# Will this change to a Trainium2 kernel pass its check?

The kernel runs 3 model parts in a row (w2v, aftf, olmo1) on the 8 cores of one Trainium2 chip. It is written with Tile and Bass and kept as a source tree under src/, which a build step joins into one file. The check builds it, runs it in the instruction-level simulator with the race detector on, and compares the outputs with a reference. The source before the change passes.

## The change

~~~diff
--- a/src/aftf/mix.py
+++ b/src/aftf/mix.py
@@ -24,12 +24,13 @@
     for r in range(4):
         step = nc.tensor.matmul(K.A.bank(bank)[:, 128 * r : 512], lhsT=src[:, r, :], rhs=K.A["nearT"][:, columns(r)], start=r == 0, stop=r == 3, skip_group_check=True)
     return s.pe.tick(step)
-def run(K):
+def run(K, loads=()):
     nc, a = K.nc, K.A
     vec, m = a["vec2"], a["negmax"]
     heT, hvT, sig, heN, hvN, rden = (a[n] for n in ("heT", "hvT", "sig", "heN", "hvN", "rden"))
     with section(K, "mix") as s:
         k, full = project(K, s, 0, "wk2", a["bkrow"][:, :])
+        K.stream.put(K, s, loads, full)
         s.dve.wait(full)
         top = s.dve.tick(nc.vector.tensor_reduce(out=m[:, 4:5], in_=k, axis=AX.X, op=ALU.max, negate=True))
         s.act.wait(top)
@@ -43,14 +44,13 @@
         gate = s.act.tick(nc.scalar.activation(out=sig[:, :], in_=q, func=ACTF.Sigmoid, bias=vec[:, BQ : BQ + 1], scale=1.0))
         hv = flip(K, s, a.half(0)[:, 0:512], hvT, hvN, both)
         s.dve.wait(weigh(K, s, 4, heN, he))
-        part = s.dve.tick(nc.vector.reciprocal(rden[:, :], a.bank(4)))
+        s.dve.wait(s.dve.tick(nc.vector.reciprocal(rden[:, :], a.bank(4))), gate)
+        part = s.dve.tick(nc.vector.tensor_tensor(out=rden[:, :], in0=rden[:, :], in1=sig[:, :], op=ALU.mult))
         s.dve.wait(weigh(K, s, 5, hvN, hv), part)
-        part = s.dve.tick(nc.vector.tensor_tensor(out=rden[:, :], in0=rden[:, :], in1=a.bank(5), op=ALU.mult))
-        s.dve.wait(part, gate)
         dst = a["mix2_s"][:, :, :].rearrange("p s (h i) -> p h s i", h=2)
         for h in range(2):
             two = lambda t: t[:, 256 * h : 256 * h + 256].rearrange("p (s i) -> p s i", i=32)
-            step = nc.vector.tensor_tensor(out=dst[:, h], in0=two(rden), in1=two(sig), op=ALU.mult)
+            step = nc.vector.tensor_tensor(out=dst[:, h], in0=two(rden), in1=two(a.bank(5)), op=ALU.mult)
         s.dve.tick(step)
         s.last(s.pe, a["x1_d"], a["wk2"], a["wv2"], a["wq2"], a["bkrow"], a["ones"], a["ident"], a["nearT"])
         s.last(s.dve, heT, hvT, sig, heN, hvN, rden, a["mix2_s"], vec, m, *a.pair[0:3])
--- a/src/common/exchange.py
+++ b/src/common/exchange.py
@@ -10,16 +10,19 @@
         K.round = (cc, iter(cc.sems))
         yield
         assert next(K.round[1], None) is None, "the round has transfers left"
-def send(K, dst, src, **how):
+def send(K, dst, src, later, **how):
     cc, sems = K.round
     arrived = next(sems)
     with K.nc.named_scope("send_" + src.tensor.name):
         inc = cc.remote_dma_broadcast_einops(dst, src, remote_sem=arrived, **how)
+        if later:
+            return lambda: cc.wait_inc(arrived, inc, acquire=[dst], block_collective=True)
         cc.wait_inc(arrived, inc, acquire=[dst])
-def gather(K, dst, src):
-    send(K, dst, src, repeat="R p c -> S p R c")
-def scatter(K, dst, src):
-    send(K, dst, src, rearrange="R p S c -> S p R c")
+def gather(K, dst, src, later=False):
+    flat = src if len(src.shape) == 2 else src.rearrange("p k t -> p (k t)")
+    return send(K, dst, flat, later, repeat="R p c -> S p R c")
+def scatter(K, dst, src, later=False):
+    return send(K, dst, src, later, rearrange="R p S c -> S p R c")
 def to_root(K, dst, parts):
     cc, sems = K.round
     arrived = next(sems)
--- a/src/common/mlp.py
+++ b/src/common/mlp.py
@@ -49,7 +49,7 @@
     with section(K, f"mlp_{p.hid}_{len(ups)}{len(downs)}") as s:
         banks = Banks(K, s)
         if beside:
-            beside.into(s)
+            beside.into(s, (4,))
         for other, steps in ((None, up(K, s, p, banks, ups)), (beside, down(K, s, p, banks, downs))):
             for _ in steps:
                 if banks.i == 1:
--- a/src/common/project.py
+++ b/src/common/project.py
@@ -1,6 +1,6 @@
 from src.common import norms
 from src.common.section import section
-from src.common.types import ALU
+from src.common.types import ACTF, ALU
 def matmuls(K, p):
     nc, a, T = K.nc, K.A, p.T
     mix, w = a[p.mix], a[p.w]
@@ -28,16 +28,23 @@
         s.last(s.pool, x, a[p.scratch], a["power"], a[p.after])
 def columns(K, p):
     nc, a, T = K.nc, K.A, p.T
-    z, h, vec, ps = a[p.z], a[p.h], a[p.vec], a.half(p.bank + 2)
+    z, h, vec = a[p.z], a[p.h], a[p.vec]
     with section(K, "columns_" + p.h) as s:
-        for k in range(8):
-            x = z[p.at : p.at + T, :].rearrange("p (f k) -> p f k", k=8)[:, :, k]
-            step = nc.tensor.transpose(ps[:, T * k : T * k + T], x, a["ident"][p.at : p.at + T, p.at : p.at + T])
-        s.dve.wait(s.pe.tick(step))
-        for k in range(8):
-            s1, s2 = vec[:, p.gain + k : p.gain + k + 1], vec[:, p.bias + k : p.bias + k + 1]
-            step = nc.vector.tensor_scalar(out=h[:, k, :], in0=ps[:, T * k : T * k + T], scalar1=s1, scalar2=s2, op0=ALU.mult, op1=ALU.add)
-        s.dve.tick(step)
+        for half, clock in enumerate((s.dve, s.act)):
+            ps = a.half(p.bank + 2 + half)
+            for k in range(4):
+                x = z[p.at : p.at + T, :].rearrange("p (f k) -> p f k", k=8)[:, :, 4 * half + k]
+                step = nc.tensor.transpose(ps[:, T * k : T * k + T], x, a["ident"][p.at : p.at + T, p.at : p.at + T])
+            clock.wait(s.pe.tick(step))
+            for k in range(4):
+                c = 4 * half + k
+                g, b = vec[:, p.gain + c : p.gain + c + 1], vec[:, p.bias + c : p.bias + c + 1]
+                out, in_ = h[:, c, :], ps[:, T * k : T * k + T]
+                if half:
+                    step = nc.scalar.activation(out=out, in_=in_, func=ACTF.Identity, bias=b, scale=g)
+                else:
+                    step = nc.vector.tensor_scalar(out=out, in0=in_, scalar1=g, scalar2=b, op0=ALU.mult, op1=ALU.add)
+            clock.tick(step)
+            s.last(clock, h, vec, a.pair[p.bank // 2 + 1])
         s.last(s.pe, z, a["ident"])
-        s.last(s.dve, h, vec, a.pair[p.bank // 2 + 1])
 
--- a/src/common/stream.py
+++ b/src/common/stream.py
@@ -1,5 +1,5 @@
 from src.common.section import section, whole
-RING = 4
+RING = 8
 class Stream:
     def __init__(self, tc):
         self.ring = [tc.alloc_semaphore(f"load{i}") for i in range(RING)]
--- a/src/olmo1/gateup.py
+++ b/src/olmo1/gateup.py
@@ -1,6 +1,6 @@
 from src.common.section import section
 from src.common.types import ACTF, ALU
-def quarter(K, q):
+def quarter(K, q, loads=()):
     nc, a = K.nc, K.A
     z, hid = a["z3_d"], a[f"hid3_s{q}"]
     names = (f"gate{q}", f"upw{q}")
@@ -12,6 +12,8 @@
                     lhsT = a[w][:, c // 8, c % 8, 128 * j : 128 * j + 128]
                     step = nc.tensor.matmul(ps[:, i, 0:256], lhsT=lhsT, rhs=z[:, :, 32 * c : 32 * c + 32], start=c == 0, stop=c == 15)
                 full = s.pe.tick(step)
+                if s.pe.n == 1:
+                    K.stream.put(K, s, loads, full)
                 if i == 0:
                     s.act.wait(full)
                     ready = s.act.tick(nc.scalar.activation(out=sg[:, :], in_=ps[:, 0, 0:256], func=ACTF.Silu))
--- a/src/olmo1/plan.py
+++ b/src/olmo1/plan.py
@@ -1,11 +1,11 @@
 from src.common.types import BF16, F32
 KB = 1024
-GATE_AT = (0, 46, 86, 70)
-DOWN_AT = (26, 34, 181, 143)
+GATE_AT = (0, 46, 86, 26)
+DOWN_AT = (70, 78, 181, 143)
 PLAN = {
-    **{f"gate{i}": (GATE_AT[i] * KB, (128, 2, 8, 256), BF16, (2, 2, 12, 13)[i], 16) for i in range(4)},
-    **{f"upw{i}": (GATE_AT[i] * KB + 8 * KB, (128, 2, 8, 256), BF16, (2, 2, 12, 13)[i], 16) for i in range(4)},
-    **{f"dn{i}": (DOWN_AT[i] * KB, (128, 8, 2, 256), BF16, (15, 15, 14, 14)[i], 17) for i in range(4)},
+    **{f"gate{i}": (GATE_AT[i] * KB, (128, 2, 8, 256), BF16, (2, 2, 12, 15)[i], 16) for i in range(4)},
+    **{f"upw{i}": (GATE_AT[i] * KB + 8 * KB, (128, 2, 8, 256), BF16, (2, 2, 12, 15)[i], 16) for i in range(4)},
+    **{f"dn{i}": (DOWN_AT[i] * KB, (128, 8, 2, 256), BF16, (13, 13, 14, 14)[i], 17) for i in range(4)},
     "z3_s": (67 * KB, (128, 16, 32), BF16, 15, 16),
     "z3_d": (135 * KB, (128, 8, 512), BF16, 11, 16),
     "sel": (44 * KB, (32, 224), BF16, 14, 17),
--- a/src/schedule.py
+++ b/src/schedule.py
@@ -25,21 +25,17 @@
     A, B, (C, D), P = GROUP["A"], GROUP["B"], aftf_groups.STRIPES, aftf_groups.PROJECT
     load_(K, "first", load.first(K))
     load.vectors(K)
-    load.biases(K)
-    load_(K, "heads", aftf_load.positions(K) + load.heads(K))
+    load_(K, "heads", load.heads(K) + aftf_load.positions(K) + load.kept(K))
     consts.make(K)
-    with exchange.round_of(K, 7, "h0_d0", "h0_d1", "mixA_d", "mixB_d", "hA_d", "pA_d0", "pA_d1"):
-        w2v_enter.run(K, 0)
+    with exchange.round_of(K, 6, "h0_1", "mixA_d", "mixB_d", "hA_d", "pA_d0", "pA_d1"):
         load.cast(K, 0, 16)
-        for b in range(2):
-            project.columns(K, w2v_enter.COLUMNS[b])
-            gather_rows(K, f"h0_d{b}", f"h0_s{b}")
-            if b == 0:
-                w2v_enter.run(K, 1)
+        w2v_enter.run(K)
+        gather(K, "h0_1", "h0_s")
+        load.biases(K)
         load.cast(K, 16, 39)
+        qkv.run(K, 0)
+        near.run(K)
         load.residual(K)
-        near.run(K)
-        qkv.run(K, 0)
         qkv.run(K, 1, load.second(K) + aftf_load.early(K))
         aftf_load.vectors(K)
         olmo1_load.vectors(K)
@@ -51,14 +47,14 @@
         project.matmuls(K, A)
         project.norm(K, A)
         project.columns(K, A)
-        gather_rows(K, "hA_d", "hA_s")
-        attend.steps(K, both, 5)
+        gather(K, "hA_d", "hA_s")
+        attend.steps(K, both, 6)
         mlp.run(K, A, range(4), loads=olmo1_load.gate_up(K, 0) + olmo1_load.gate_up(K, 1))
         mlp.run(K, A, downs=range(4), beside=both)
+        scatter(K, "mixB_d", "mixB_s")
         scatter(K, "pA_d0", "pA_s0")
         mlp.run(K, A, downs=range(4, 8))
         scatter(K, "pA_d1", "pA_s1")
-        scatter(K, "mixB_d", "mixB_s")
         aftf_load.cast(K)
         olmo1_load.cast(K)
     with exchange.round_of(K, 5, "x1_d", "hB_d", "mix2_d", "h2_d0", "h2_d1"):
@@ -66,12 +62,12 @@
         enter.run(K, a["yA"])
         project.matmuls(K, B)
         project.columns(K, aftf_groups.ENTER)
-        gather_rows(K, "x1_d", "x1_s")
+        x1 = gather(K, "x1_d", "x1_s", later=True)
         project.norm(K, B)
         project.columns(K, B)
-        gather_rows(K, "hB_d", "hB_s")
-        load_(K, "aftf_late", aftf_load.late(K))
-        mix.run(K)
+        x1()
+        gather(K, "hB_d", "hB_s")
+        mix.run(K, aftf_load.late(K))
         scatter(K, "mix2_d", "mix2_s")
         mlp.run(K, B, range(3))
         project.matmuls(K, P)
@@ -79,10 +75,10 @@
         mlp.run(K, B, (3,))
         for p in (C, D):
             project.columns(K, p)
-            gather_rows(K, p.hd, p.h)
+            gather(K, p.hd, p.h)
         mlp.run(K, B, downs=(0, 1, 2, 3))
     with exchange.round_of(K, 8, "y0_root", "p2_0_d0", "p2_0_d1", "p2_1_d0", "p2_1_d1", "pB_d0", "pB_d1", "z3_d"):
-        mlp.run(K, C, range(4), range(4), loads=olmo1_load.gate_up(K, 3))
+        mlp.run(K, C, range(4), range(4), loads=olmo1_load.down(K, 0) + olmo1_load.down(K, 1))
         scatter(K, "p2_0_d0", "p2_0_s0")
         mlp.run(K, C, downs=range(4, 8))
         scatter(K, "p2_0_d1", "p2_0_s1")
@@ -91,25 +87,24 @@
         olmo1_enter.run(K, a["y2"])
         mlp.run(K, B, downs=(4, 5))
         olmo1_enter.columns(K)
-        exchange.gather(K, a["z3_d"][:, :, :], a["z3_s"][:, :, :].rearrange("p c t -> p (c t)"))
+        z3 = gather(K, "z3_d", "z3_s", later=True)
         mlp.run(K, B, downs=(6, 7))
-        scatter(K, "pB_d0", "pB_s0")
-        scatter(K, "pB_d1", "pB_s1")
-        mlp.run(K, D, downs=range(8), loads=olmo1_load.gate_up(K, 2))
-        scatter(K, "p2_1_d0", "p2_1_s0")
-        scatter(K, "p2_1_d1", "p2_1_s1")
+        mlp.run(K, D, downs=range(8))
+        z3()
+        for name in ("pB_{}0", "pB_{}1", "p2_1_{}0", "p2_1_{}1"):
+            scatter(K, name.format("d"), name.format("s"))
+        gateup.quarter(K, 0, olmo1_load.gate_up(K, 2) + olmo1_load.gate_up(K, 3))
         stores.send_stripes(K, a["y0_root"], w2v.A.stripes, a["yA"])
-        gateup.quarter(K, 0)
         finish.run(K, B)
         finish.run(K, D)
     with exchange.round_of(K, 9, "y0_root", "y1_root", "res3", "hid3_d0", "hid3_d1", "hid3_d2", "hid3_d3", "y2_root0", "y2_root1"):
         scatter(K, "res3", "y2c")
         down.selector(K)
-        load_(K, "olmo1_4", olmo1_load.down(K, 0) + olmo1_load.down(K, 1) + olmo1_load.down(K, 2) + olmo1_load.down(K, 3))
+        load_(K, "olmo1_4", olmo1_load.down(K, 2) + olmo1_load.down(K, 3))
         for q in range(4):
             if q:
                 gateup.quarter(K, q)
-            exchange.gather(K, a[f"hid3_d{q}"][:, :, :], a[f"hid3_s{q}"][:, :, :].rearrange("p j t -> p (j t)"))
+            gather(K, f"hid3_d{q}", f"hid3_s{q}")
             if q == 1:
                 stores.send_stripes(K, a["y0_root"], w2v.B.stripes, a["yB"])
                 stores.send_stripes(K, a["y1_root"], ((0, 1), (256, 1)), a["y2"])
@@ -120,8 +115,8 @@
             stores.send_columns(K, a[f"y2_root{i}"], a[f"y3_{i}"])
     for i in range(2):
         stores.store(K, 2, a[f"y2_root{i}"], 128 * i)
-def gather_rows(K, dst, src):
-    exchange.gather(K, K.A[dst][:, :, :], K.A[src][:, :, :].rearrange("p k t -> p (k t)"))
+def gather(K, dst, src, later=False):
+    return exchange.gather(K, K.A[dst][:, :, :], K.A[src][:, :, :], later)
 def scatter(K, dst, src):
     exchange.scatter(K, K.A[dst][:, :, :], K.A[src][:, :, :])
 
--- a/src/w2v/attend.py
+++ b/src/w2v/attend.py
@@ -15,19 +15,21 @@
         self.K, self.s, self.i = K, None, 0
         self.todo = [u for g in groups for b in range(2) for u in units(g, b)]
         self.exps, self.scaled, self.flipped, self.copied, self.mixed = [], [], [], [], []
-    def into(self, s):
-        self.s = s
-        return self
+    def into(self, s, flips):
+        assert len(self.flipped) == len(self.copied) or self.flipped[-1][1] in flips, "transposes wait in a bank that is given up"
+        self.s, self.flips = s, flips
     def ends(self, i):
         return 0 <= i < len(self.todo) and (i + 1 == len(self.todo) or self.todo[i + 1][:2] != self.todo[i][:2])
     def step(self):
         K, s, i, n = self.K, self.s, self.i, len(self.todo)
         if 0 <= i - 4 < n:
-            self.copied.append(copy(K, s, self.todo[i - 4], i - 4, self.flipped[i - 4]))
+            self.copied.append(copy(K, s, self.todo[i - 4], i - 4, *self.flipped[i - 4]))
         if i < n:
-            self.exps.append(weigh(K, s, self.todo[i], i, self.exps[-2:-1], self.flipped[i - 4 : i - 3]))
+            self.exps.append(weigh(K, s, self.todo[i], i, self.exps[-2:-1], [m for m, _ in self.flipped[i - 4 : i - 3]]))
         if 0 <= i - 3 < n:
-            self.flipped.append(flip(K, s, i - 3, self.scaled[i - 3], self.copied[-1:]))
+            n_free = len(self.flips) - 1
+            bank = self.flips[(i - 3) % len(self.flips)]
+            self.flipped.append(flip(K, s, i - 3, bank, self.scaled[i - 3], self.copied[-1 - n_free : -n_free or None]))
         if 0 <= i - 1 < n:
             self.scaled.append(scale(K, s, i - 1, self.exps[i - 1]))
         if self.ends(i - 4):
@@ -59,23 +61,23 @@
     s.dve.wait(s.dve.tick(nc.vector.reciprocal(st[:, 2:3], st[:, 1:2])))
     s.last(s.dve, p, att)
     return s.dve.tick(nc.vector.tensor_scalar(out=p[:, :], in0=p[:, :], scalar1=st[:, 2:3], scalar2=None, op0=ALU.mult))
-def flip(K, s, i, ready, bank_free):
-    nc, p, ps = K.nc, K.A[f"p{i % 4}"], K.A.half(4)
+def flip(K, s, i, bank, ready, bank_free):
+    nc, p, ps = K.nc, K.A[f"p{i % 4}"], K.A.half(bank)
     s.pe.wait(ready, *bank_free)
     for r in range(5):
         step = nc.tensor.transpose(ps[:, 128 * r : 128 * r + 128], p[:, 128 * r : 128 * r + 128], K.A["ident"][:, :])
-    s.last(s.pe, p, K.A["ident"], K.A.pair[2])
-    return s.pe.tick(step)
-def copy(K, s, unit, i, ready):
+    s.last(s.pe, p, K.A["ident"], K.A.pair[bank // 2])
+    return s.pe.tick(step), bank
+def copy(K, s, unit, i, ready, bank):
     nc, a = K.nc, K.A
     _, b, e, _, c = unit
-    cols = a.half(4)[:, 0:640].rearrange("p (r t) -> p r t", r=5)
+    cols = a.half(bank)[:, 0:640].rearrange("p (r t) -> p r t", r=5)
     clock, put = (s.dve, nc.vector.tensor_copy) if i % 4 == 3 else (s.act, nc.scalar.copy)
     clock.wait(ready)
     for e1 in (0, 1) if e is None else (e,):
         pT, n = a[f"pT{2 * b + e1}"], 64 if e is None else 128
         step = put(pT[:, :, c : c + n], cols[:, :, 64 * e1 : 64 * e1 + 64] if e is None else cols)
-        s.last(clock, pT, a.pair[2])
+        s.last(clock, pT, a.pair[bank // 2])
     return clock.tick(step)
 def mix(K, s, g, b, ready, bank_free):
     nc, a, n = K.nc, K.A, g.spans[b][1]
@@ -93,7 +95,7 @@
     return s.dve.tick(step)
 def steps(K, attend, n):
     with section(K, f"attend{attend.i}") as s:
-        attend.into(s)
+        attend.into(s, (4, 6))
         for _ in range(n):
             attend.step()
 
--- a/src/w2v/enter.py
+++ b/src/w2v/enter.py
@@ -1,16 +1,61 @@
-from types import SimpleNamespace
 from src.common import norms
 from src.common.section import section
-from src.w2v.config import EPS
+from src.common.types import ACTF, ALU
+from src.w2v.config import BLOCK, EPS
 from src.w2v.load import BA, GA
-COLUMNS = [SimpleNamespace(T=80, at=0, z=f"xe{b}", h=f"h0_s{b}", vec="vec1", gain=GA, bias=BA, bank=2 * b) for b in range(2)]
-def run(K, b):
+TILES, ROWS = 5, 80
+def run(K):
     nc, a = K.nc, K.A
-    x, sc = a[f"xe{b}"], a["st1"][0:80, b, :]
-    with section(K, f"enter_w2v{b}") as s:
-        ready = norms.mean_var(s, nc, sc, norms.stats(s, nc, x, sc))
-        s.dve.wait(norms.rstd(s, nc, sc, EPS, a["power"][0:80, 0:1], ready))
-        s.dve.tick(norms.normalize(nc, x[:, :], x[:, :], sc))
-        s.last(s.dve, x, a["st1"])
-        s.last(s.pool, a["power"])
+    with section(K, "enter_w2v") as s:
+        seen = [stats(K, s, t) for t in range(2)]
+        rows = norms.stats(s, nc, a["xe1"], a["st1"][0:ROWS, TILES, :])
+        z = [normalize(K, s, t, seen[t]) for t in range(2)]
+        seen.append(stats(K, s, 2))
+        row_columns(K, s, rows, lambda: seen.append(stats(K, s, 3)))
+        seen.append(stats(K, s, 4))
+        z += [normalize(K, s, t, seen[t]) for t in range(2, TILES)]
+        flip(K, s, z)
+        s.last(s.pe, a["ident"], a["xe1"], *(a[f"xt{t}"] for t in range(TILES)))
+        s.last(s.pool, a["st1"], a["power"])
+        for e in (s.act, s.dve):
+            s.last(e, a["h0_0"], a["h0_s"], a["vec1"], a["st1"], a.pair[0], a.pair[1])
+def stats(K, s, t):
+    return norms.stats(s, K.nc, K.A[f"xt{t}"], K.A["st1"][:, t, :])
+def normalize(K, s, t, ready):
+    nc, x, sc = K.nc, K.A[f"xt{t}"][:, :], K.A["st1"][:, t, :]
+    ready = norms.rstd(s, nc, sc, EPS, K.A["power"][:, 0:1], norms.mean_var(s, nc, sc, ready))
+    s.act.wait(norms.shift(s, nc, sc, ready))
+    return s.act.tick(nc.scalar.activation(out=x, in_=x, func=ACTF.Identity, bias=sc[:, 14:15], scale=sc[:, 1:2]))
+def empty(K, s, clock, out, in_, k, full):
+    nc, vec = K.nc, K.A["vec1"]
+    g, b = vec[:, GA + k : GA + k + 1], vec[:, BA + k : BA + k + 1]
+    clock.wait(full)
+    if clock is s.act:
+        return s.act.tick(nc.scalar.activation(out=out, in_=in_, func=ACTF.Identity, bias=b, scale=g))
+    return s.dve.tick(nc.vector.tensor_scalar(out=out, in0=in_, scalar1=g, scalar2=b, op0=ALU.mult, op1=ALU.add))
+def row_columns(K, s, ready, between):
+    nc, a, sc = K.nc, K.A, K.A["st1"][0:ROWS, TILES, :]
+    x = a["xe1"]
+    ready = norms.rstd(s, nc, sc, EPS, a["power"][0:ROWS, 0:1], norms.mean_var(s, nc, sc, ready))
+    s.dve.wait(ready)
+    s.pe.wait(s.dve.tick(norms.normalize(nc, x[:, :], x[:, :], sc)))
+    between()
+    for half, clock in enumerate((s.act, s.dve)):
+        ps = a.half(2 + half)
+        for k in range(4):
+            c = x[:, :].rearrange("p (f k) -> p f k", k=8)[:, :, 4 * half + k]
+            step = nc.tensor.transpose(ps[:, ROWS * k : ROWS * k + ROWS], c, a["ident"][0:ROWS, 0:ROWS])
+        full = s.pe.tick(step)
+        for k in range(4):
+            empty(K, s, clock, a["h0_s"][:, 4 * half + k, :], ps[:, ROWS * k : ROWS * k + ROWS], 4 * half + k, full)
+def flip(K, s, z):
+    nc, a, emptied = K.nc, K.A, []
+    s.pe.wait(*z)
+    for k in range(8):
+        ps = a.half(k % 2)[:, 0:BLOCK]
+        s.pe.wait(*emptied[k - 2 : k - 1])
+        for t in range(TILES):
+            x = a[f"xt{t}"][:, :].rearrange("p (f k) -> p f k", k=8)[:, :, k]
+            step = nc.tensor.transpose(ps[:, 128 * t : 128 * t + 128], x, a["ident"][:, :])
+        emptied.append(empty(K, s, (s.act, s.dve)[k % 2], a["h0_0"][:, k, :], ps, k, s.pe.tick(step)))
 
--- a/src/w2v/load.py
+++ b/src/w2v/load.py
@@ -4,15 +4,16 @@
 from src.w2v.config import A, B, rows
 GA, BA, BQ, BK, BV, GM, BM, BUP = 0, 8, 16, 17, 18, 19, 27, 35
 def first(K):
-    x, out = K.ins["w2v_x"], []
-    for b in range(2):
-        t = K.A[f"xe{b}"]
-        out.append((t, t[0:64, :], x[bass.ds(K.rank * 64 + 640 * b, 64), :]))
-        out.append((t, t[64:80, :], x[bass.ds(K.rank * 16 + 640 * b + 512, 16), :]))
+    x, xe, xt = K.ins["w2v_x"], K.A["xe1"], [K.A[f"xt{t}"] for t in range(5)]
+    tiles = [(xt[t], xt[t][:, :], x[128 * t : 128 * t + 128, :]) for t in range(5)]
+    rest = [(xe, xe[0:64, :], x[bass.ds(K.rank * 64 + 640, 64), :]), (xe, xe[64:80, :], x[bass.ds(K.rank * 16 + 1152, 16), :])]
+    return tiles[:2] + rest + tiles[2:]
+def kept(K):
+    out = []
     for g in (A, B):
         t = K.A[f"x{g.name}b"]
         for h, (start, step) in enumerate(g.stripes):
-            out.append((t, t[32 * h : 32 * h + 32, :], rows(x, start, step, K.rank * 32, 32)))
+            out.append((t, t[32 * h : 32 * h + 32, :], rows(K.ins["w2v_x"], start, step, K.rank * 32, 32)))
     return out
 def heads(K):
     return [folded(K, f"w{n}1", "w2v_w_" + n) for n in "vkq"]
--- a/src/w2v/plan.py
+++ b/src/w2v/plan.py
@@ -1,9 +1,11 @@
 from src.common.types import BF16, F32
 KB = 1024
 PLAN = {
-    **{f"xe{b}": ((46 + 2 * b) * KB, (80, 1024), BF16, 0, 0) for b in range(2)},
-    **{f"h0_s{b}": (50 * KB + 1280 * b, (128, 8, 80), BF16, 0, 1) for b in range(2)},
-    **{f"h0_d{b}": (10 * KB * b, (128, 8, 640), BF16, 0, 1) for b in range(2)},
+    **{f"xt{t}": ((46 + 2 * t) * KB, (128, 1024), BF16, 0, 0) for t in range(5)},
+    "xe1": (56 * KB, (80, 1024), BF16, 0, 0),
+    "h0_s": (58 * KB, (128, 8, 80), BF16, 0, 1),
+    "h0_0": (0, (128, 8, 640), BF16, 0, 1),
+    "h0_1": (10 * KB, (128, 8, 640), BF16, 0, 1),
     "wq1": (121 * KB, (128, 8, 128), BF16, 0, 1),
     "wk1": (123 * KB, (128, 8, 128), BF16, 0, 1),
     "wv1": (125 * KB, (128, 8, 128), BF16, 0, 1),
@@ -44,7 +46,7 @@
     "vec1": (197 * KB, (128, 40), F32, 0, 13),
     "bo1": (66 * KB, (96, 1024), BF16, 0, 1),
     "bd1": (68 * KB, (96, 1024), BF16, 0, 13),
-    "st1": (62 * KB + 512, (128, 2, 16), F32, 0, 1),
+    "st1": (62 * KB + 512, (128, 6, 16), F32, 0, 1),
     "stg1": (197 * KB + 768, (128, 2, 16), F32, 4, 13),
     "att1": (63 * KB, (128, 20, 4), F32, 2, 6),
     "zg": (64 * KB, (96, 1024), BF16, 4, 7),
--- a/src/w2v/qkv.py
+++ b/src/w2v/qkv.py
@@ -2,30 +2,33 @@
 from src.common.types import ACTF, ALU
 from src.w2v.config import BLOCK
 from src.w2v.load import BK, BQ, BV
-def parts(h, k):
+def parts(K, b, k):
+    h = K.A[f"h0_{b}"]
+    if b == 0:
+        return h[:, k, 0:512], h[:, k, 512:640]
     return h[:, :, 80 * k : 80 * k + 64], h[:, :, 80 * k + 64 : 80 * k + 80]
 def run(K, b, loads=()):
     nc, a = K.nc, K.A
-    h, vec, kT, v = a[f"h0_d{b}"], a["vec1"], a["kT"], a["v"]
+    vec, kT, v = a["vec1"], a["kT"], a["v"]
     with section(K, f"qkv{b}") as s:
-        vT = biased(K, s, a["vT"], 0, a.pair[0], BV, s.pe.tick(columns(K, a.pair[0], "wv1", h)))
+        vT = biased(K, s, a["vT"], 0, a.pair[0], BV, s.pe.tick(columns(K, a.pair[0], "wv1", b)))
         K.stream.put(K, s, loads, vT)
-        biased(K, s, kT, BLOCK * b, a.pair[1], BK, s.pe.tick(columns(K, a.pair[1], "wk1", h)))
-        queries(K, s, b, s.pe.tick(columns(K, a.pair[2], "wq1", h)))
+        biased(K, s, kT, BLOCK * b, a.pair[1], BK, s.pe.tick(columns(K, a.pair[1], "wk1", b)))
+        queries(K, s, b, s.pe.tick(columns(K, a.pair[2], "wq1", b)))
         s.pe.wait(vT)
         ps = a.half(6)[:, 0:640]
         for t in range(5):
             step = nc.tensor.transpose(ps[:, 128 * t : 128 * t + 128], a["vT"][:, 128 * t : 128 * t + 128], a["ident"][:, :])
         s.act.wait(s.pe.tick(step))
         s.act.tick(nc.scalar.copy(v[:, 5 * b : 5 * b + 5, :], ps.rearrange("p (t f) -> p t f", t=5)))
-        s.last(s.pe, h, a["wk1"], a["wq1"], a["wv1"], a["vT"], a["ident"])
+        s.last(s.pe, a[f"h0_{b}"], a["wk1"], a["wq1"], a["wv1"], a["vT"], a["ident"])
         s.last(s.act, kT, v, vec, a.pair[0], a.pair[1], a.pair[3])
         s.last(s.dve, a["qA"], a["qB"], vec, a.pair[2])
-def columns(K, ps, w, h):
+def columns(K, ps, w, b):
     nc, a = K.nc, K.A
     for half, n in ((0, 512), (1, 128)):
         for k in range(8):
-            step = nc.tensor.matmul(ps[:, half, 0:n], lhsT=a[w][:, k, :], rhs=parts(h, k)[half], start=k == 0, stop=k == 7)
+            step = nc.tensor.matmul(ps[:, half, 0:n], lhsT=a[w][:, k, :], rhs=parts(K, b, k)[half], start=k == 0, stop=k == 7)
     return step
 def biased(K, s, out, c0, ps, bias, full):
     s.act.wait(full)
~~~

## Review

The change moves tiles in the plans, splits transposes over banks and engines, and delays some waits of broadcasts. The order of all sections in src/schedule.py decides which tiles live together. What order of loads, gathers, sections and rounds does the unchanged schedule hold?

~~~text
$ cat -n src/schedule.py | sed -n '1,80p'
1	from src.aftf import enter, mix, near
2	from src.aftf import groups as aftf_groups
3	from src.aftf import load as aftf_load
4	from src.aftf import plan as aftf_plan
5	from src.common import arena, consts, exchange, finish, mlp, project, stores
6	from src.common.context import Kernel
7	from src.olmo1 import down, gateup
8	from src.olmo1 import enter as olmo1_enter
9	from src.olmo1 import load as olmo1_load
10	from src.olmo1 import plan as olmo1_plan
11	from src.w2v import attend, load, qkv
12	from src.w2v import enter as w2v_enter
13	from src.w2v import config as w2v
14	from src.w2v import plan as w2v_plan
15	from src.w2v.groups import GROUP
16	PLAN = {**consts.PLAN, **w2v_plan.PLAN, **aftf_plan.PLAN, **olmo1_plan.PLAN}
17	def run(tc, ins, outs):
18	    nc = tc.nc
19	    with nc.sbuf_tensor("arena", [128, arena.SIZE // 4], arena.F32) as slab:
20	        K = Kernel(tc, ins, outs, arena.Arena(nc, slab, PLAN))
21	        with tc.manual_schedule():
22	            stages(K)
23	def stages(K):
24	    a, load_ = K.A, K.stream.issue
25	    A, B, (C, D), P = GROUP["A"], GROUP["B"], aftf_groups.STRIPES, aftf_groups.PROJECT
26	    load_(K, "first", load.first(K))
27	    load.vectors(K)
28	    load.biases(K)
29	    load_(K, "heads", aftf_load.positions(K) + load.heads(K))
30	    consts.make(K)
31	    with exchange.round_of(K, 7, "h0_d0", "h0_d1", "mixA_d", "mixB_d", "hA_d", "pA_d0", "pA_d1"):
32	        w2v_enter.run(K, 0)
33	        load.cast(K, 0, 16)
34	        for b in range(2):
35	            project.columns(K, w2v_enter.COLUMNS[b])
36	            gather_rows(K, f"h0_d{b}", f"h0_s{b}")
37	            if b == 0:
38	                w2v_enter.run(K, 1)
39	        load.cast(K, 16, 39)
40	        load.residual(K)
41	        near.run(K)
42	        qkv.run(K, 0)
43	        qkv.run(K, 1, load.second(K) + aftf_load.early(K))
44	        aftf_load.vectors(K)
45	        olmo1_load.vectors(K)
46	        aftf_load.biases(K)
47	        both = attend.Attend(K, (w2v.A, w2v.B))
48	        attend.steps(K, both, 12)
49	        scatter(K, "mixA_d", "mixA_s")
50	        attend.steps(K, both, 4)
51	        project.matmuls(K, A)
52	        project.norm(K, A)
53	        project.columns(K, A)
54	        gather_rows(K, "hA_d", "hA_s")
55	        attend.steps(K, both, 5)
56	        mlp.run(K, A, range(4), loads=olmo1_load.gate_up(K, 0) + olmo1_load.gate_up(K, 1))
57	        mlp.run(K, A, downs=range(4), beside=both)
58	        scatter(K, "pA_d0", "pA_s0")
59	        mlp.run(K, A, downs=range(4, 8))
60	        scatter(K, "pA_d1", "pA_s1")
61	        scatter(K, "mixB_d", "mixB_s")
62	        aftf_load.cast(K)
63	        olmo1_load.cast(K)
64	    with exchange.round_of(K, 5, "x1_d", "hB_d", "mix2_d", "h2_d0", "h2_d1"):
65	        finish.run(K, A)
66	        enter.run(K, a["yA"])
67	        project.matmuls(K, B)
68	        project.columns(K, aftf_groups.ENTER)
69	        gather_rows(K, "x1_d", "x1_s")
70	        project.norm(K, B)
71	        project.columns(K, B)
72	        gather_rows(K, "hB_d", "hB_s")
73	        load_(K, "aftf_late", aftf_load.late(K))
74	        mix.run(K)
75	        scatter(K, "mix2_d", "mix2_s")
76	        mlp.run(K, B, range(3))
77	        project.matmuls(K, P)
78	        project.norm(K, P)
79	        mlp.run(K, B, (3,))
80	        for p in (C, D):
~~~

The remaining lines of the same file hold the last rounds. Which calls close rounds three and four?

~~~text
$ cat -n src/schedule.py | sed -n '80,126p'
80	        for p in (C, D):
81	            project.columns(K, p)
82	            gather_rows(K, p.hd, p.h)
83	        mlp.run(K, B, downs=(0, 1, 2, 3))
84	    with exchange.round_of(K, 8, "y0_root", "p2_0_d0", "p2_0_d1", "p2_1_d0", "p2_1_d1", "pB_d0", "pB_d1", "z3_d"):
85	        mlp.run(K, C, range(4), range(4), loads=olmo1_load.gate_up(K, 3))
86	        scatter(K, "p2_0_d0", "p2_0_s0")
87	        mlp.run(K, C, downs=range(4, 8))
88	        scatter(K, "p2_0_d1", "p2_0_s1")
89	        mlp.run(K, D, range(4))
90	        finish.run(K, C)
91	        olmo1_enter.run(K, a["y2"])
92	        mlp.run(K, B, downs=(4, 5))
93	        olmo1_enter.columns(K)
94	        exchange.gather(K, a["z3_d"][:, :, :], a["z3_s"][:, :, :].rearrange("p c t -> p (c t)"))
95	        mlp.run(K, B, downs=(6, 7))
96	        scatter(K, "pB_d0", "pB_s0")
97	        scatter(K, "pB_d1", "pB_s1")
98	        mlp.run(K, D, downs=range(8), loads=olmo1_load.gate_up(K, 2))
99	        scatter(K, "p2_1_d0", "p2_1_s0")
100	        scatter(K, "p2_1_d1", "p2_1_s1")
101	        stores.send_stripes(K, a["y0_root"], w2v.A.stripes, a["yA"])
102	        gateup.quarter(K, 0)
103	        finish.run(K, B)
104	        finish.run(K, D)
105	    with exchange.round_of(K, 9, "y0_root", "y1_root", "res3", "hid3_d0", "hid3_d1", "hid3_d2", "hid3_d3", "y2_root0", "y2_root1"):
106	        scatter(K, "res3", "y2c")
107	        down.selector(K)
108	        load_(K, "olmo1_4", olmo1_load.down(K, 0) + olmo1_load.down(K, 1) + olmo1_load.down(K, 2) + olmo1_load.down(K, 3))
109	        for q in range(4):
110	            if q:
111	                gateup.quarter(K, q)
112	            exchange.gather(K, a[f"hid3_d{q}"][:, :, :], a[f"hid3_s{q}"][:, :, :].rearrange("p j t -> p (j t)"))
113	            if q == 1:
114	                stores.send_stripes(K, a["y0_root"], w2v.B.stripes, a["yB"])
115	                stores.send_stripes(K, a["y1_root"], ((0, 1), (256, 1)), a["y2"])
116	        stores.store(K, 0, a["y0_root"])
117	        stores.store(K, 1, a["y1_root"])
118	        for i in range(2):
119	            down.run(K, i)
120	            stores.send_columns(K, a[f"y2_root{i}"], a[f"y3_{i}"])
121	    for i in range(2):
122	        stores.store(K, 2, a[f"y2_root{i}"], 128 * i)
123	def gather_rows(K, dst, src):
124	    exchange.gather(K, K.A[dst][:, :, :], K.A[src][:, :, :].rearrange("p k t -> p (k t)"))
125	def scatter(K, dst, src):
126	    exchange.scatter(K, K.A[dst][:, :, :], K.A[src][:, :, :])
~~~

Those lines showed rounds three and four in full; in round three the scatters come in the order p2_0_s, pB_s, p2_1_s, and then send_stripes sends yA into y0_root. Next comes the exchange. How does a round claim semaphores and tiles, and what does wait_inc acquire?

~~~text
$ cat -n src/common/exchange.py | sed -n '1,37p'
1	from contextlib import contextmanager
2	from concourse import mybir
3	from concourse.replica_groups import get_cc_xor_peer_info
4	from src.common.section import whole
5	from src.common.types import CORES, GROUPS
6	@contextmanager
7	def round_of(K, transfers, *filled):
8	    outs = [whole(K.A[n]) for n in filled]
9	    with K.tc.collective(replica_groups=GROUPS, shared_outs=outs, sems=transfers) as cc:
10	        K.round = (cc, iter(cc.sems))
11	        yield
12	        assert next(K.round[1], None) is None, "the round has transfers left"
13	def send(K, dst, src, **how):
14	    cc, sems = K.round
15	    arrived = next(sems)
16	    with K.nc.named_scope("send_" + src.tensor.name):
17	        inc = cc.remote_dma_broadcast_einops(dst, src, remote_sem=arrived, **how)
18	        cc.wait_inc(arrived, inc, acquire=[dst])
19	def gather(K, dst, src):
20	    send(K, dst, src, repeat="R p c -> S p R c")
21	def scatter(K, dst, src):
22	    send(K, dst, src, rearrange="R p S c -> S p R c")
23	def to_root(K, dst, parts):
24	    cc, sems = K.round
25	    arrived = next(sems)
26	    for place, src in parts(0):
27	        K.nc.gpsimd.dma_start(out=place, in_=src)
28	    for arm in K.tc.SwitchCoreId([mybir.EngineType.Pool], n=128):
29	        rank = arm.logical % CORES
30	        if rank:
31	            peer = get_cc_xor_peer_info(arm.logical, rank)
32	            for place, src in parts(rank):
33	                cc.remote_dma(place, src, remote_sem=arrived, pid=peer.peer_pid, routing_id=peer.peer_routing_id, dma_engine_mask=peer.peer_dma_mask)
34	        else:
35	            masks = [get_cc_xor_peer_info(arm.logical + r, r).peer_dma_mask for r in range(1, CORES)]
36	            cc.wait_entry_barrier(synchronizes=[whole(dst)])
37	            cc.wait_inc(arrived, len(parts(0)) * sum(m.bit_count() for m in masks), acquire=[whole(dst)])
~~~

Line 9 showed the round opening a collective whose shared_outs are the whole filled tiles, line 15 one semaphore per transfer, and line 18 passing acquire=[dst]. Where does the arena place tiles, and what declares their phases?

~~~text
$ cat -n src/common/arena.py | sed -n '1,28p'
1	from src.common.types import BF16, F32
2	SIZE = 207 * 1024
3	PAIRS = 4
4	def width(shape, dtype):
5	    n = 4 if dtype == F32 else 2
6	    for d in shape[1:]:
7	        n *= d
8	    return n
9	def check(plan):
10	    rows = [(o, o + width(s, t), a, b, n) for n, (o, s, t, a, b) in plan.items()]
11	    for i, (lo, hi, a, b, n) in enumerate(rows):
12	        assert hi <= SIZE and lo % 32 == 0, f"{n} ends at {hi}"
13	        for lo2, hi2, a2, b2, n2 in rows[:i]:
14	            assert hi <= lo2 or hi2 <= lo or b < a2 or b2 < a, f"{n} and {n2} share bytes in stages {max(a, a2)}..{min(b, b2)}"
15	class Arena:
16	    def __init__(self, nc, slab, plan):
17	        check(plan)
18	        base = nc.lookup_mloc(slab).addr
19	        self.t = {n: nc.alloc_sbuf_tensor_at(n, list(s), t, offset=base + o) for n, (o, s, t, _, _) in plan.items()}
20	        for name, shape in (("y0_root", [1280, 1024]), ("y1_root", [512, 1024]), ("y2_root0", [128, 2048]), ("y2_root1", [128, 2048])):
21	            self.t[name] = nc.dram_tensor(name, shape, BF16)
22	        self.pair = [nc.alloc_psum_tensor(f"pair{i}", [128, 2, 512], F32) for i in range(PAIRS)]
23	    def __getitem__(self, name):
24	        return self.t[name]
25	    def bank(self, i):
26	        return self.pair[i // 2][:, i % 2, :]
27	    def half(self, i):
28	        return self.pair[i // 2][:, i % 2, :].bitcast(BF16)
~~~

The arena asserted at line 14 that no two plan rows overlap in bytes and stages. Which tiles and stages does the w2v plan place at the bytes the change reuses?

~~~text
$ cat -n src/w2v/plan.py | sed -n '1,51p'
1	from src.common.types import BF16, F32
2	KB = 1024
3	PLAN = {
4	    **{f"xe{b}": ((46 + 2 * b) * KB, (80, 1024), BF16, 0, 0) for b in range(2)},
5	    **{f"h0_s{b}": (50 * KB + 1280 * b, (128, 8, 80), BF16, 0, 1) for b in range(2)},
6	    **{f"h0_d{b}": (10 * KB * b, (128, 8, 640), BF16, 0, 1) for b in range(2)},
7	    "wq1": (121 * KB, (128, 8, 128), BF16, 0, 1),
8	    "wk1": (123 * KB, (128, 8, 128), BF16, 0, 1),
9	    "wv1": (125 * KB, (128, 8, 128), BF16, 0, 1),
10	    "vT": (190 * KB, (128, 640), BF16, 1, 1),
11	    "qA": (135 * KB, (128, 512), BF16, 1, 6),
12	    "qB": (136 * KB, (128, 768), BF16, 1, 6),
13	    "kT": (137 * KB + 512, (128, 1280), BF16, 1, 6),
14	    "v": (140 * KB, (128, 10, 128), BF16, 1, 6),
15	    "p0": (142 * KB + 512, (128, 640), BF16, 2, 6),
16	    "p1": (142 * KB + 1792, (128, 640), BF16, 2, 6),
17	    "p2": (142 * KB + 3072, (128, 640), BF16, 2, 6),
18	    "p3": (142 * KB + 4352, (128, 640), BF16, 2, 6),
19	    **{f"pT{i}": ((181 * KB, 147 * KB + 512)[i // 2] + 4480 * (i % 2), (128, 5, 448), BF16, 2, 6) for i in range(4)},
20	    "wo1": (70 * KB, (128, 8, 1024), BF16, 0, 7),
21	    "wup1": (86 * KB, (128, 8, 512), BF16, 0, 9),
22	    "wdn1": (94 * KB, (128, 4, 1024), BF16, 0, 11),
23	    "xA": (102 * KB, (64, 1024), F32, 0, 8),
24	    "xB": (106 * KB, (96, 1024), F32, 0, 13),
25	    "xAb": (110 * KB, (64, 1024), BF16, 0, 1),
26	    "xBb": (112 * KB, (96, 1024), BF16, 0, 1),
27	    "mixA_s": (114 * KB, (128, 8, 64), BF16, 2, 4),
28	    "mixA_d": (115 * KB, (128, 8, 64), BF16, 0, 4),
29	    "mixB_s": (116 * KB, (128, 8, 96), BF16, 3, 7),
30	    "mixB_d": (117 * KB + 512, (128, 8, 96), BF16, 0, 7),
31	    "hA_s": (121 * KB, (128, 8, 64), BF16, 4, 6),
32	    "hB_s": (122 * KB, (128, 8, 96), BF16, 7, 9),
33	    "hA_d": (127 * KB, (128, 8, 512), BF16, 0, 6),
34	    "hB_d": (143 * KB, (128, 8, 768), BF16, 7, 9),
35	    "hidA": (159 * KB, (128, 4, 512), BF16, 6, 6),
36	    "hidB": (159 * KB, (128, 4, 768), BF16, 9, 11),
37	    **{f"pA_s{h}": (165 * KB + 4096 * h, (128, 8, 256), BF16, 6, 8) for h in range(2)},
38	    **{f"pA_d{h}": (173 * KB + 4096 * h, (128, 8, 256), BF16, 0, 8) for h in range(2)},
39	    **{f"pB_s{h}": (181 * KB + 6144 * h, (128, 8, 384), BF16, 11, 13) for h in range(2)},
40	    **{f"pB_d{h}": (143 * KB + 6144 * h, (128, 8, 384), BF16, 11, 13) for h in range(2)},
41	    "yA": (193 * KB, (64, 1024), BF16, 8, 10),
42	    "yB": (195 * KB, (96, 1024), BF16, 13, 14),
43	    "vec1_b": (199 * KB, (128, 40), BF16, 0, 1),
44	    "vec1": (197 * KB, (128, 40), F32, 0, 13),
45	    "bo1": (66 * KB, (96, 1024), BF16, 0, 1),
46	    "bd1": (68 * KB, (96, 1024), BF16, 0, 13),
47	    "st1": (62 * KB + 512, (128, 2, 16), F32, 0, 1),
48	    "stg1": (197 * KB + 768, (128, 2, 16), F32, 4, 13),
49	    "att1": (63 * KB, (128, 20, 4), F32, 2, 6),
50	    "zg": (64 * KB, (96, 1024), BF16, 4, 7),
51	}
~~~

The w2v plan places wo1 at 70 KB until stage 7 and xe1, h0_s, st1 between 48 and 63 KB. The OLMo plan holds the moved gate, up and down tiles. Which rows of it share the moved bytes and which stages do they carry?

~~~text
$ cat -n src/olmo1/plan.py | sed -n '1,22p'
1	from src.common.types import BF16, F32
2	KB = 1024
3	GATE_AT = (0, 46, 86, 70)
4	DOWN_AT = (26, 34, 181, 143)
5	PLAN = {
6	    **{f"gate{i}": (GATE_AT[i] * KB, (128, 2, 8, 256), BF16, (2, 2, 12, 13)[i], 16) for i in range(4)},
7	    **{f"upw{i}": (GATE_AT[i] * KB + 8 * KB, (128, 2, 8, 256), BF16, (2, 2, 12, 13)[i], 16) for i in range(4)},
8	    **{f"dn{i}": (DOWN_AT[i] * KB, (128, 8, 2, 256), BF16, (15, 15, 14, 14)[i], 17) for i in range(4)},
9	    "z3_s": (67 * KB, (128, 16, 32), BF16, 15, 16),
10	    "z3_d": (135 * KB, (128, 8, 512), BF16, 11, 16),
11	    "sel": (44 * KB, (32, 224), BF16, 14, 17),
12	    "sel_f": (45 * KB, (32, 224), F32, 14, 14),
13	    "res3": (20 * KB, (32, 8, 256), BF16, 16, 17),
14	    **{f"hid3_s{q}": ((62 + q) * KB, (128, 2, 256), BF16, 16, 17) for q in range(4)},
15	    **{f"hid3_d{q}": ((102 + 8 * q) * KB, (128, 8, 512), BF16, 16, 17) for q in range(4)},
16	    "sg0": (193 * KB, (128, 256), F32, 16, 16),
17	    "sg1": (194 * KB, (128, 256), F32, 16, 16),
18	    **{f"y3_{i}": (66 * KB + 512 * i, (128, 256), BF16, 17, 17) for i in range(2)},
19	    "y2c": (16 * KB, (32, 8, 256), BF16, 15, 17),
20	    "vec3": (197 * KB + 320, (128, 16), F32, 0, 15),
21	    "vec3_b": (197 * KB + 384, (128, 16), BF16, 0, 5),
22	}
~~~

In the OLMo plan dn0 and dn1 move to 70 to 86 KB, and gate3 with upw3 to 26 to 42 KB. Attend now flips into banks 4 and 6 across sections. Which banks do its matmuls use, and which mark frees each?

~~~text
$ cat -n src/w2v/attend.py | sed -n '1,80p'
1	from src.common.section import section
2	from src.common.types import ACTF, ALU, AX
3	from src.w2v.config import BLOCK
4	def units(g, b):
5	    q0, n = g.spans[b]
6	    return [(g, b, e, q0 + 128 * i, 128 * i) for i in range(n // 128) for e in range(2)] + [(g, b, None, q0 + n - 64, n - 64)]
7	def pieces(g, b):
8	    q, end = g.spans[b][0], sum(g.spans[b])
9	    while q < end:
10	        stop = min(end, (q // 256 + 1) * 256)
11	        yield q - g.spans[b][0], q // 256, q % 256 // 32, (stop - q) // 32
12	        q = stop
13	class Attend:
14	    def __init__(self, K, groups):
15	        self.K, self.s, self.i = K, None, 0
16	        self.todo = [u for g in groups for b in range(2) for u in units(g, b)]
17	        self.exps, self.scaled, self.flipped, self.copied, self.mixed = [], [], [], [], []
18	    def into(self, s):
19	        self.s = s
20	        return self
21	    def ends(self, i):
22	        return 0 <= i < len(self.todo) and (i + 1 == len(self.todo) or self.todo[i + 1][:2] != self.todo[i][:2])
23	    def step(self):
24	        K, s, i, n = self.K, self.s, self.i, len(self.todo)
25	        if 0 <= i - 4 < n:
26	            self.copied.append(copy(K, s, self.todo[i - 4], i - 4, self.flipped[i - 4]))
27	        if i < n:
28	            self.exps.append(weigh(K, s, self.todo[i], i, self.exps[-2:-1], self.flipped[i - 4 : i - 3]))
29	        if 0 <= i - 3 < n:
30	            self.flipped.append(flip(K, s, i - 3, self.scaled[i - 3], self.copied[-1:]))
31	        if 0 <= i - 1 < n:
32	            self.scaled.append(scale(K, s, i - 1, self.exps[i - 1]))
33	        if self.ends(i - 4):
34	            self.mixed.append(mix(K, s, *self.todo[i - 4][:2], self.copied[-2:], self.mixed[-1:]))
35	        self.i += 1
36	def weigh(K, s, unit, i, pair_free, p_free):
37	    nc, a = K.nc, K.A
38	    g, b, e, q0, _ = unit
39	    q, kT, pair, p, att = a["q" + g.name], a["kT"], a.pair[i % 2], a[f"p{i % 4}"], a["att1"]
40	    st = att[:, i, :]
41	    s.pe.wait(*pair_free)
42	    for half in range(2):
43	        c = BLOCK * b + 320 * half
44	        for e1 in (0, 1) if e is None else (e,):
45	            rows = slice(64 * e1, 64 * e1 + 64)
46	            out, cols = (pair[rows, half, 0:320], slice(q0, q0 + 64)) if e is None else (pair[:, half, 0:320], slice(q0, q0 + 128))
47	            step = nc.tensor.matmul(out, lhsT=q[rows, cols], rhs=kT[rows, c : c + 320], start=True, stop=True)
48	    s.dve.wait(s.pe.tick(step))
49	    top = s.dve.tick(nc.vector.tensor_reduce(out=st[:, 0:1], in_=pair[:, :, 0:320], axis=AX.XY, op=ALU.max, negate=True))
50	    s.act.wait(top, *p_free)
51	    out = p[:, :].rearrange("p (h c) -> p h c", h=2)
52	    s.last(s.pe, q, kT)
53	    s.last(s.act, pair, att, p)
54	    return s.act.tick(nc.scalar.activation(out=out, in_=pair[:, :, 0:320], func=ACTF.Exp, bias=st[:, 0:1], scale=1.0, accum_out=st[:, 1:2]))
55	def scale(K, s, i, ready):
56	    nc, p, att = K.nc, K.A[f"p{i % 4}"], K.A["att1"]
57	    st = att[:, i, :]
58	    s.dve.wait(ready)
59	    s.dve.wait(s.dve.tick(nc.vector.reciprocal(st[:, 2:3], st[:, 1:2])))
60	    s.last(s.dve, p, att)
61	    return s.dve.tick(nc.vector.tensor_scalar(out=p[:, :], in0=p[:, :], scalar1=st[:, 2:3], scalar2=None, op0=ALU.mult))
62	def flip(K, s, i, ready, bank_free):
63	    nc, p, ps = K.nc, K.A[f"p{i % 4}"], K.A.half(4)
64	    s.pe.wait(ready, *bank_free)
65	    for r in range(5):
66	        step = nc.tensor.transpose(ps[:, 128 * r : 128 * r + 128], p[:, 128 * r : 128 * r + 128], K.A["ident"][:, :])
67	    s.last(s.pe, p, K.A["ident"], K.A.pair[2])
68	    return s.pe.tick(step)
69	def copy(K, s, unit, i, ready):
70	    nc, a = K.nc, K.A
71	    _, b, e, _, c = unit
72	    cols = a.half(4)[:, 0:640].rearrange("p (r t) -> p r t", r=5)
73	    clock, put = (s.dve, nc.vector.tensor_copy) if i % 4 == 3 else (s.act, nc.scalar.copy)
74	    clock.wait(ready)
75	    for e1 in (0, 1) if e is None else (e,):
76	        pT, n = a[f"pT{2 * b + e1}"], 64 if e is None else 128
77	        step = put(pT[:, :, c : c + n], cols[:, :, 64 * e1 : 64 * e1 + 64] if e is None else cols)
78	        s.last(clock, pT, a.pair[2])
79	    return clock.tick(step)
80	def mix(K, s, g, b, ready, bank_free):
~~~

Hazards to work: the flip pending between sections in bank 4 or 6, and loads over old weights. Which banks does mlp take?

~~~text
$ cat -n src/common/mlp.py | sed -n '1,58p'
1	from src.common.section import section
2	from src.common.types import ACTF
3	def chunks(T):
4	    n = 8 if 8 * T <= 512 else 4
5	    return [(r, n) for r in range(0, 8, n)]
6	class Banks:
7	    def __init__(self, K, s):
8	        self.K, self.s, self.i, self.emptied = K, s, 0, []
9	    def take(self, n):
10	        self.s.pe.wait(*self.emptied[-2:-1] if self.i > 1 else ())
11	        self.i += 1
12	        return self.K.A.bank(6 + (self.i - 1) % 2)[:, 0:n]
13	    def give(self, mark):
14	        self.emptied.append(mark)
15	        return mark
16	def up(K, s, p, banks, tiles):
17	    nc, a, T = K.nc, K.A, p.T
18	    h, w, hid = a[p.hd], a[p.wup], a[p.hid]
19	    for j in tiles:
20	        for r0, nr in chunks(T):
21	            ps = banks.take(nr * T)
22	            for k in range(8):
23	                cols = h[:, r0 : r0 + nr, T * k : T * k + T]
24	                mm = nc.tensor.matmul(ps, lhsT=w[:, k, 128 * j : 128 * j + 128], rhs=cols, start=k == 0, stop=k == 7)
25	            s.act.wait(s.pe.tick(mm))
26	            b, out = a[p.vec][:, p.bup + j : p.bup + j + 1], hid[:, j, r0 * T : r0 * T + nr * T]
27	            s.last(s.pe, h, w)
28	            s.last(s.act, hid, a[p.vec], a.pair[3])
29	            banks.give(s.act.tick(nc.scalar.activation(out=out, in_=ps, func=ACTF.Gelu_apprx_tanh, bias=b)))
30	            yield
31	def down(K, s, p, banks, tiles):
32	    nc, a, T = K.nc, K.A, p.T
33	    w, hid = a[p.wdn], a[p.hid]
34	    s.pe.wait(*banks.emptied[-1:])
35	    for j in tiles:
36	        for r0, nr in chunks(T):
37	            ps = banks.take(nr * T)
38	            for k in range(4):
39	                mm = nc.tensor.matmul(ps, lhsT=w[:, k, 128 * j : 128 * j + 128], rhs=hid[:, k, r0 * T : r0 * T + nr * T], start=k == 0, stop=k == 3)
40	            e, copy = ((s.dve, nc.vector.tensor_copy), (s.act, nc.scalar.copy))[banks.i % 2]
41	            e.wait(s.pe.tick(mm))
42	            out = a[f"{p.ps}{j // 4}"]
43	            s.last(s.pe, w, hid)
44	            s.last(e, out, a.pair[3])
45	            banks.give(e.tick(copy(out[:, r0 : r0 + nr, T * (j % 4) : T * (j % 4) + T], ps.rearrange("p (s t) -> p s t", t=T))))
46	            yield
47	def run(K, p, ups=(), downs=(), beside=None, loads=()):
48	    a = K.A
49	    with section(K, f"mlp_{p.hid}_{len(ups)}{len(downs)}") as s:
50	        banks = Banks(K, s)
51	        if beside:
52	            beside.into(s)
53	        for other, steps in ((None, up(K, s, p, banks, ups)), (beside, down(K, s, p, banks, downs))):
54	            for _ in steps:
55	                if banks.i == 1:
56	                    K.stream.put(K, s, loads, (s.pe, 1))
57	                if other:
58	                    other.step()
~~~

Line 12 of mlp.py takes bank 6 or 7, so no mlp step touches bank 4, and Attend's into asserts that the pending flip lies in bank 4 there. The schedule diff moves send_stripes of yA behind gateup.quarter 0, and yA lies at 193 KB where the OLMo plan puts sg0 and sg1. Which tiles does quarter 0 write, and when?

~~~text
$ cat -n src/olmo1/gateup.py | sed -n '1,22p'
1	from src.common.section import section
2	from src.common.types import ACTF, ALU
3	def quarter(K, q):
4	    nc, a = K.nc, K.A
5	    z, hid = a["z3_d"], a[f"hid3_s{q}"]
6	    names = (f"gate{q}", f"upw{q}")
7	    with section(K, f"gateup{q}") as s:
8	        for j in range(2):
9	            ps, sg = a.pair[(2 * q + j) % 4], a[f"sg{j}"]
10	            for i, w in enumerate(names):
11	                for c in range(16):
12	                    lhsT = a[w][:, c // 8, c % 8, 128 * j : 128 * j + 128]
13	                    step = nc.tensor.matmul(ps[:, i, 0:256], lhsT=lhsT, rhs=z[:, :, 32 * c : 32 * c + 32], start=c == 0, stop=c == 15)
14	                full = s.pe.tick(step)
15	                if i == 0:
16	                    s.act.wait(full)
17	                    ready = s.act.tick(nc.scalar.activation(out=sg[:, :], in_=ps[:, 0, 0:256], func=ACTF.Silu))
18	            s.dve.wait(full, ready)
19	            done = s.dve.tick(nc.vector.tensor_tensor(out=hid[:, j, :], in0=sg[:, :], in1=ps[:, 1, 0:256], op=ALU.mult))
20	            s.free(done, a.pair[(2 * q + j) % 4], sg)
21	        s.last(s.pe, z, *(a[w] for w in names))
22	        s.last(s.dve, hid)
~~~

Quarter 0 writes sg0 and sg1 on ACT (lines 9 and 17), the bytes 193 to 195 KB that hold yA, ahead of the moved send_stripes of yA. Does the library report a read of bytes that another tensor has overwritten, and where does it do so?

~~~text
$ grep -rnE '(overwritten|clobber|another tensor|stale|last written by|uninitiali[sz]ed).*(tensor|read|memloc|tile)' lib/concourse
(library or docs, not printed)
~~~

The grep pointed to bass_interp_rust.pyi lines 453 and 1131, which check for uninitialized reads, without showing whether ownership by tensor is tracked. Which reads does the check at 453 cover, and when is it off?

~~~text
$ cat -n lib/concourse/bass_interp_rust.pyi | sed -n '446,470p'
(library or docs, not printed)
~~~

By the stub, the read check is on by default and raises on bytes never written or last written through a tensor other than the one read; it is off for runs that do not test data values. The moved read itself is in stores.send_stripes, which takes yA as its source. Does it read yA straight from SBUF, and does it pass through to_root?

~~~text
$ cat -n src/common/stores.py | sed -n '1,11p'
1	from src.common import exchange
2	from src.w2v.config import rows
3	def send_stripes(K, dst, stripes, src):
4	    def parts(rank):
5	        return [(rows(dst, first, step, 32 * rank, 32), src[32 * h : 32 * h + 32, :]) for h, (first, step) in enumerate(stripes)]
6	    exchange.to_root(K, dst, parts)
7	def send_columns(K, dst, src):
8	    exchange.to_root(K, dst, lambda rank: [(dst[:, 256 * rank : 256 * rank + 256], src[:, :])])
9	def store(K, out, src, row=0):
10	    with K.tc.If(K.rank == 0):
11	        K.nc.sync.dma_start(out=K.outs[out][row : row + src.shape[0], :], in_=src[:, :])
~~~

A remaining point is the send of yA behind quarter 0. Does the changed kernel stop in the simulator's check on bytes of another tensor?

## Verdict

1. The change moves send_stripes of yA (schedule.py 101) behind gateup.quarter 0. yA fills 193 to 195 KB on 64 partitions (w2v/plan.py 41). sg0 and sg1 take 193 and 194 KB, 1024 bytes each, on 128 partitions (olmo1/plan.py 16, 17).
2. Quarter 0 writes both on ACT (gateup.py 9, 17). Before, the send came first in program order; now the writes do, and the send reads the new bytes.
3. arena.check does not object: it compares declared stages, yA ending at 10 and sg starting at 16, though yA is read later.
4. stores.py 5 and exchange.py 27 and 33 send yA from SBUF. By the library stub, the shadow memory raises by default when bytes were last written through another tensor. A bad read likely stops the run before NaN or wrong outputs are compared.
5. Attend: after 22 steps flip 18 waits in bank 4, as into demands; mlp takes banks 6 and 7 (mlp.py 12). Closed.
6. dn0 and dn1 take the old bytes of gate3 and upw3 at the same load point. Closed.
7. Open, weighed lower: the load lists of w2v and AFTF, near.py and mix.py were not read; nor was a semaphore limit for RING 8.

Forecast: bad read.

## The check

~~~text
tile_stack_w2v_aftf_olmo1.py: 35 modules, 1115 lines
E   concourse.bass_interp.WorkerFailure: Worker process crashed during simulation: 1 (exit code 1), 2 (exit code 1), 3 (exit code 1), 4 (exit code 1), 5 (exit code 1), 6 (exit code 1), 7 (exit code 1), 8 (exit code 1)
E   Worker 1 raised RuntimeError: Attempt to read data for sbuf tensor timed_kernel/yA_148 (id: 61) accessed memory that's potentially conflicting with
E     - timed_kernel/sg0_225 (debug: Some(OpDebugInfo(OpDebugInfoData { op_name: None, tensorizer_id: None, filename: Some("tile_stack_w2v_aftf_olmo1.py"), lineno: Some(385), bass_funcname: Some("common_arena__Arena.__init__"), kernel_name: Some("test_tile_stack_w2v_aftf_olmo1:timed_kernel"), 
E     - timed_kernel/sg1_226 (debug: Some(OpDebugInfo(OpDebugInfoData { op_name: None, tensorizer_id: None, filename: Some("tile_stack_w2v_aftf_olmo1.py"), lineno: Some(385), bass_funcname: Some("common_arena__Arena.__init__"), kernel_name: Some("test_tile_stack_w2v_aftf_olmo1:timed_kernel"), 
E    [len(self.mem_ids) = 144]
E   caused by RuntimeError: in instruction I-2458: OpDebugInfo(OpDebugInfoData { op_name: None, tensorizer_id: None, filename: Some("tile_stack_w2v_aftf_olmo1.py"), lineno: Some(441), bass_funcname: Some("common_exchange__to_root"), kernel_name: Some("test_tile_stack_w2v_aftf_olmo1:timed_kernel"), 
E   (The other workers' errors are in this exception's `raised`, and on stderr.)
1 failed
~~~

## Finding the cause

The run stopped in to_root on a read of yA that conflicts with sg0 and sg1, as the trace gave it. One possible cure that keeps the later send gives sg0 and sg1 other bytes; the plans show bo2 at 199 to 201 KB until stage 8. Which lines place or name tiles at 198 to 202 KB, and who reads bo2?

~~~text
$ grep -rnE 'bo2|vec1_b|bd2|\((19[89]|20[0-6]) \* KB' src
src/common/consts.py:4:    "ident": (203 * KB, (128, 128), BF16, 0, 17),
src/common/consts.py:5:    "power": (203 * KB + 256, (128, 8), F32, 0, 17),
src/common/consts.py:6:    "ones": (204 * KB, (1, 512), BF16, 0, 17),
src/aftf/groups.py:4:PROJECT = SimpleNamespace(T=MINE, mix="mix2_d", w="wo2", x="xC", z="zg2", scratch="stg2", row=1, eps=EPS, after="bd2", bank=0)
src/aftf/plan.py:23:    "zg2": (205 * KB, (64, 1024), BF16, 8, 15),
src/aftf/plan.py:30:    "bo2": (199 * KB, (64, 1024), BF16, 5, 8),
src/aftf/plan.py:31:    "bd2": (201 * KB, (64, 1024), BF16, 5, 15),
src/aftf/plan.py:33:    "vec2_b": (198 * KB, (128, 40), BF16, 0, 7),
src/aftf/plan.py:35:    "negmax": (198 * KB + 512, (128, 8), F32, 0, 10),
src/aftf/plan.py:36:    "bkrow": (198 * KB + 128, (1, 128), BF16, 0, 10),
src/aftf/enter.py:12:        s.pool.tick(nc.gpsimd.tensor_tensor(out=a["xC"][:, :], in0=x[:, :], in1=a["bo2"][:, :], op=ALU.add))
src/aftf/enter.py:14:        s.last(s.pool, x, a["xC"], a["bo2"], a["power"])
src/aftf/load.py:13:    nc.sync.dma_start(out=K.A["bo2"][:, :], in_=i["aftf_b_o"][:].unsqueeze(0).broadcast_to([64, 1024]))
src/aftf/load.py:14:    nc.sync.dma_start(out=K.A["bd2"][:, :], in_=i["aftf_b_mdown"][:].unsqueeze(0).broadcast_to([64, 1024]))
src/w2v/plan.py:45:    "vec1_b": (199 * KB, (128, 40), BF16, 0, 1),
src/w2v/load.py:23:    nc, i, s = K.nc, K.ins, K.A["vec1_b"]
src/w2v/load.py:28:    K.nc.gpsimd.tensor_copy(K.A["vec1"][:, c0:c1], K.A["vec1_b"][:, c0:c1])
~~~

The grep answered that bo2 is named last in aftf/enter.py lines 12 and 14, and that the other rows at 199 to 201 KB are vec1_b, stages 0 to 1; bd2 starts at 201 KB. Does the check pass with sg0 and sg1 at 199 and 200 KB and the send left behind quarter 0?

The message names a read of yA that meets bytes of sg0 and sg1, in an instruction of to_root. The change moved stores.send_stripes of yA in src/schedule.py from before gateup.quarter 0 to after it. Quarter 0 writes sg0 and sg1 at src/olmo1/gateup.py line 17, and src/olmo1/plan.py lines 16 and 17 place them at 193 and 194 KB, each 256 F32 values or 1024 bytes wide. yA starts at 193 KB and holds 1024 BF16 values or 2048 bytes (src/w2v/plan.py line 41), so all its bytes are overwritten before the send. The arena's assertion stayed silent because the plan row of yA ends at stage 10, although the send comes later.

~~~diff
--- a/src/olmo1/plan.py
+++ b/src/olmo1/plan.py
@@ -13,8 +13,8 @@
     "res3": (20 * KB, (32, 8, 256), BF16, 16, 17),
     **{f"hid3_s{q}": ((62 + q) * KB, (128, 2, 256), BF16, 16, 17) for q in range(4)},
     **{f"hid3_d{q}": ((102 + 8 * q) * KB, (128, 8, 512), BF16, 16, 17) for q in range(4)},
-    "sg0": (193 * KB, (128, 256), F32, 16, 16),
-    "sg1": (194 * KB, (128, 256), F32, 16, 16),
+    "sg0": (199 * KB, (128, 256), F32, 16, 16),
+    "sg1": (200 * KB, (128, 256), F32, 16, 16),
     **{f"y3_{i}": (66 * KB + 512 * i, (128, 256), BF16, 17, 17) for i in range(2)},
     "y2c": (16 * KB, (32, 8, 256), BF16, 15, 17),
     "vec3": (197 * KB + 320, (128, 16), F32, 0, 15),
~~~

The check likely passes: sg0 and sg1 fill 199 to 201 KB, where bo2 is last named in the enter section of the second round, and yA keeps its bytes until the later send. What was not read of the change leaves some risk of a second failure.

~~~text
tile_stack_w2v_aftf_olmo1.py: 35 modules, 1115 lines
Relative error of output 0 in the simulator: 3.564e-03
Relative error of output 1 in the simulator: 4.761e-03
Relative error of output 2 in the simulator: 5.763e-03
1 passed
~~~

## Why

The change moved stores.send_stripes of yA in src/schedule.py from before gateup.quarter 0 to after it. Quarter 0 writes sg0 and sg1 (src/olmo1/gateup.py line 17), which src/olmo1/plan.py placed at 193 and 194 KB, on the bytes of yA (src/w2v/plan.py line 41). The assertion at src/common/arena.py line 14 objects where bytes and declared stages both overlap; yA's row ends at 10 and those of sg0 and sg1 start at 16, so it stayed silent. The check stopped in to_root on a read of yA that met sg0 and sg1. With just these two tiles moved to 199 and 200 KB and the send left late, it passed. Here the send of yA held when it came before quarter 0's writes or shared no bytes with them, and failed when it followed writes over its bytes.

Read before the verdict: src/schedule.py:1-80, src/schedule.py:80-126, src/common/exchange.py:1-37, src/common/arena.py:1-28, src/w2v/plan.py:1-51, src/olmo1/plan.py:1-22, src/w2v/attend.py:1-80, src/common/mlp.py:1-58, src/olmo1/gateup.py:1-22, lib/concourse/bass_interp_rust.pyi:446-470, src/common/stores.py:1-11.
